# Will this change to a Trainium2 kernel pass its check?

The kernel runs 3 model parts in a row (llama1b, internvit, internlm) on the 8 cores of one Trainium2 chip. It is written with Tile and Bass and kept as a source tree under src/, which a build step joins into one file. The check builds it, runs it in the instruction-level simulator with the race detector on, and compares the outputs with a reference. The source before the change passes.

## The change

~~~diff
--- a/src/common/output.py
+++ b/src/common/output.py
@@ -14,7 +14,7 @@
     def span(self, of, key):
         at, blocks, half = self.parts[key]
         return of[at : at + blocks * P, 1024 * half : 1024 * half + 1024]
-    def stage(self, y, key, ready, rank):
+    def stage(self, y, key, ready):
         kit, x, n = self.kit, self.exchanges[key], self.parts[key][1]
         yield ready
         bank = yield from kit.bank((P, n, P), BF16)
--- a/src/internvit/run.py
+++ b/src/internvit/run.py
@@ -78,5 +78,5 @@
         yield event
     kit.arena.split([4, 6])
     for i, cols in enumerate(config.SPANS):
-        weave.add(f"output 1 {i}", s.rows[1].stage(y[:, cols], i, done[i], (7,)), (7,))
+        weave.add(f"output 1 {i}", s.rows[1].stage(y[:, cols], i, done[i]), (12, i))
 
--- a/src/llama1b/run.py
+++ b/src/llama1b/run.py
@@ -138,6 +138,6 @@
     weave.set(s.vectors_made)
     for g in G:
         for half in range(2):
-            part = s.rows[0].stage(s.y[:, half, config.tokens(g)], (g, half), s.y_ready[half][g], (7,))
-            weave.add(f"output 0 {g} {half}", part, (7,))
+            part = s.rows[0].stage(s.y[:, half, config.tokens(g)], (g, half), s.y_ready[half][g])
+            weave.add(f"output 0 {g} {half}", part, (12, g))
 
~~~

## Review

The diff drops the rank parameter from stage in src/common/output.py and changes the priority given to weave.add from (7,) to (12, i) or (12, g). Does the body of stage in output.py still use rank, and what does it wait for and issue?

~~~text
$ cat -n src/common/output.py | sed -n '1,60p'
1	from src.common import costs
2	from src.common.costs import DMA, PE, POOL, mm
3	from src.common.exchange import Exchange
4	from src.common.kit import BF16, P
5	from src.common.matmul import transposes
6	from src.common.stream import size_of
7	def buffers(prefix, blocks, first, last, copies=4):
8	    return {prefix + "nat": (256 * blocks, first, last, copies)}
9	class Rows:
10	    def __init__(self, kit, prefix, out, parts):
11	        self.kit, self.prefix, self.out, self.parts = kit, prefix, out, parts
12	        self.rows = kit.nc.dram_tensor(prefix + "rows", list(out.shape), BF16, addr_space="Shared")
13	        self.exchanges = {key: Exchange(self.span(self.rows, key).rearrange("(b p) (r c) -> p b r c", p=P, r=8)) for key in parts}
14	    def span(self, of, key):
15	        at, blocks, half = self.parts[key]
16	        return of[at : at + blocks * P, 1024 * half : 1024 * half + 1024]
17	    def stage(self, y, key, ready, rank):
18	        kit, x, n = self.kit, self.exchanges[key], self.parts[key][1]
19	        yield ready
20	        bank = yield from kit.bank((P, n, P), BF16)
21	        nat = yield from kit.take(self.prefix + "nat", [P, n, P])
22	        yield PE, mm(P * n)
23	        transposes(kit, bank, [y[:, b * P : b * P + P] for b in range(n)])
24	        yield from kit.copy(nat[:], bank[:], n * P, 2)
25	        bank.give()
26	        yield DMA, size_of(nat) * 4 / costs.SEND_RATE
27	        yield POOL, 0.1
28	        x.send(nat[:], queued=True, repeat="R p b c -> S p b R c")
29	        nat.give(x)
30	        yield x.landed
31	        yield DMA, size_of(self.span(self.out, key)) / costs.COPY_RATE
32	        kit.nc.sync.dma_start(out=self.span(self.out, key), in_=self.span(self.rows, key), max_dma_last_dim=2048)
~~~

The body of stage at output.py:18-32 never reads rank, and it takes a bank, a nat slot, sends with queued=True and then waits for x.landed. The changed signature raises the question of callers: which lines of src/ call stage or weave.add, and with which rank tuples?

~~~text
$ grep -rnE '\.stage\(|weave\.add\(|\.add\(f?"|rank' src
src/internvit/config.py:24:        vec.add("vit_" + v, ins[f"internvit_{v}"][:], FB if v == "b_up" else 1)
src/internvit/config.py:26:        vec.add("vit_" + v, ins[f"internvit_{v}"][:], KB)
src/internvit/mlp.py:25:def stage(kit, span, rank, w, fold, folded, h, stats_of, x_mid, y, recv, done):
src/internvit/mlp.py:31:    kit.weave.add(f"v spread {span}", kit.weave.then(stats.spread(), spread), (1, span))
src/internvit/mlp.py:34:    yield from kit.weave.all(rank, [("v up", up(kit, fold, h.out, stats, spread, hid, f, n)) for f in range(cfg.FB)])
src/internvit/mlp.py:37:    yield from kit.weave.all(rank, [("v down", down(kit, w, hid, part, d, n)) for d in range(0, 8, 2)])
src/internvit/run.py:20:    yield from enter.stage(kit, prefix, part, part, span, stat, h_out, stats_of)
src/internvit/run.py:31:        weave.add(f"v enter {i}", entered(kit, s, "v0_", x, i, stats[i], hs[i], stats_of), (1, i))
src/internvit/run.py:35:    weave.add("v load qkv", chained(load_qkv, load_o), (10, 0))
src/internvit/run.py:38:    weave.add("v fold qkv", weave.then(fold.stage(), folded), (4,))
src/internvit/run.py:43:    weave.add("v load mlp", chained(load_up, load_down, lm_weights.quarters(s.lm_gate_up, range(4))), (10, 1))
src/internvit/run.py:46:    weave.add("v fold up", weave.then(fold_up.stage(), folded_up), (4,))
src/internvit/run.py:50:        weave.add(f"v qkv {i}", weave.then(qkv.stage(kit, i, hs[i], stats_of, fold, folded, qkv_t), projected[i]), (2, i))
src/internvit/run.py:51:    weave.add("l last half", llama_run.last_half(kit, s), (8,))
src/internvit/run.py:64:        weave.add(f"v attn {i}", weave.then(attn.stage(kit, i, qkv_t, mix, mixes[i], fold_qkv.plus[:, 2:3]), over[i]), (2, i))
src/internvit/run.py:68:    weave.add("lm load 1", load_halves, (10, 2))
src/internvit/run.py:73:        weave.add(f"v out {i}", out_proj.stage(kit, i, w, mixes[i], x, x_mid, stats[i], hs[i], s.mixed[i], stats_of), (1, i))
src/internvit/run.py:74:        one = mlp.stage(kit, i, (3, i), w, fold, folded, hs[i], stats_of, x_mid, y, recv[i], done[i])
src/internvit/run.py:75:        weave.add(f"v mlp {i}", after(over, one) if i else one, (3, i))
src/internvit/run.py:81:        weave.add(f"output 1 {i}", s.rows[1].stage(y[:, cols], i, done[i], (7,)), (7,))
src/internvit/out_proj.py:22:    yield from enter.stage(kit, "v1_", x_mid[:, cols], h[:], span, stat, h_out, stats_of)
src/internvit/qkv.py:35:    kit.weave.add(f"v spread {span}", kit.weave.then(stats.spread(), spread), (1, span))
src/schedule.py:30:    kit.weave.add("loads", llama_run.loads(kit, s), (0,))
src/schedule.py:31:    kit.weave.add("llama", llama_run.controller(kit, s), (0,))
src/schedule.py:32:    kit.weave.add("vit", vit_run.controller(kit, s), (0,))
src/schedule.py:33:    kit.weave.add("lm", lm_run.controller(kit, s), (0,))
src/internlm/mlp.py:53:    kit.weave.add("lm factors", kit.weave.then(factors(kit, stats, half), ready), (1, 9))
src/internlm/weights.py:22:    rank = nc.vector.partition_id()
src/internlm/weights.py:24:    nc.vector.tensor_copy(out[:, bass.ds(rank, 1), :], kit.consts.ident[:].unsqueeze(1))
src/common/output.py:17:    def stage(self, y, key, ready, rank):
src/common/kit.py:15:        self.rank = None
src/common/kit.py:27:        return bass.ds(self.rank * size + block * CORES * size, size)
src/common/weave.py:34:    def __init__(self, name, stage, rank, at):
src/common/weave.py:35:        self.name, self.stage, self.rank = name, stage, rank
src/common/weave.py:51:    def add(self, name, stage, rank):
src/common/weave.py:52:        self.streams.append(Stream(name, stage, rank, self.now))
src/common/weave.py:83:    def all(self, rank, stages):
src/common/weave.py:87:            self.add(name, self.then(stage, ends[-1]), rank)
src/common/weave.py:95:            times = [(t, s.rank, i) for i, s in enumerate(self.streams) if (t := s.time(self.engines)) is not None]
src/common/vectors.py:17:            self.add(f"{name}{m}", vector[self.kit.own(m)])
(64 lines in all)
~~~

The print stopped at 40 of 64 lines; in it, run.py:81 of internvit is the caller of Rows.stage, weave.py:51 takes rank and weave.py:95 compares ranks beside times. Later callers are not yet shown. What do streams on blocked conditions do in weave.py?

~~~text
$ cat -n src/common/weave.py | sed -n '1,80p'
1	from src.common.costs import AFTER, DMA, SEND_END, SEND_START
2	class Event:
3	    def __init__(self):
4	        self.time, self.engine = None, None
5	class Ring:
6	    def __init__(self, slots, start=0.0):
7	        self.free = [(start, s) for s in slots]
8	        self.moves = {}
9	    def take(self):
10	        self.free.sort(key=lambda x: x[0])
11	        return self.free.pop(0)[1]
12	    def put(self, time, slot):
13	        if slot in self.moves:
14	            self.moves.pop(slot).got(time, slot)
15	        else:
16	            self.free.append((time, slot))
17	    def move(self, slots, to, new):
18	        move = Move(set(slots), to, new)
19	        for s in slots:
20	            self.moves[s] = move
21	        free, self.free = self.free, []
22	        for time, slot in free:
23	            self.put(time, slot)
24	class Move:
25	    def __init__(self, missing, to, new):
26	        self.missing, self.to, self.new, self.time = missing, to, new, 0.0
27	    def got(self, time, slot):
28	        self.missing.discard(slot)
29	        self.time = max(self.time, time)
30	        if not self.missing:
31	            for s in self.new:
32	                self.to.put(self.time, s)
33	class Stream:
34	    def __init__(self, name, stage, rank, at):
35	        self.name, self.stage, self.rank = name, stage, rank
36	        self.end, self.engine, self.wants = at, None, None
37	    def time(self, engines):
38	        w = self.wants
39	        if w is None:
40	            return self.end
41	        if isinstance(w, Event):
42	            return None if w.time is None else max(self.end, w.time)
43	        if isinstance(w, Ring):
44	            return max(self.end, min(t for t, _ in w.free)) if w.free else None
45	        return max(self.end + (0.0 if self.engine in (None, w[0]) else AFTER[self.engine]), engines[w[0]])
46	class Weave:
47	    def __init__(self):
48	        self.now, self.streams, self.log, self.current = 0.0, [], [], None
49	        self.engines = {e: 0.0 for e in AFTER}
50	        self.busy = dict.fromkeys(AFTER, 0.0)
51	    def add(self, name, stage, rank):
52	        self.streams.append(Stream(name, stage, rank, self.now))
53	    def advance(self, engine, cost):
54	        self.engines[engine] = self.now = self.engines[engine] + cost
55	    def set(self, event, after=0.0):
56	        event.time, event.engine = self.now + after, self.current and self.current.engine
57	    def queue(self, event, cost):
58	        start = max(self.now + SEND_START, self.engines[DMA])
59	        self.engines[DMA] = start + cost
60	        event.time, event.engine = start + cost + SEND_END, None
61	    def give(self, ring, slot):
62	        ring.put(self.now, slot)
63	    def step(self, s, time):
64	        self.now, w, sent = time, s.wants, None
65	        self.current = s
66	        if isinstance(w, Ring):
67	            sent = w.take()
68	        elif isinstance(w, tuple):
69	            s.engine, cost = w
70	            self.engines[s.engine] = self.now = time + cost
71	            self.busy[s.engine] += cost
72	        elif isinstance(w, Event) and w.time > s.end:
73	            s.engine = w.engine
74	        s.end = self.now
75	        try:
76	            s.wants = s.stage.send(sent)
77	        except StopIteration:
78	            self.streams.remove(s)
79	            self.log.append((self.now, s.name))
80	    def sooner(self, costs, shy=()):
~~~

Weave steps streams by estimated time, and weave.py:37-45 gives None to a stream whose Event or Ring is not ready. The selection at weave.py:95 is still unread past line 80. From that line: is rank a pure tie-break?

~~~text
$ cat -n src/common/weave.py | sed -n '80,125p'
80	    def sooner(self, costs, shy=()):
81	        shy = dict(shy)
82	        return min(costs.items(), key=lambda c: max(self.now, self.engines[c[0]]) + c[1] + shy.get(c[0], 0.0))
83	    def all(self, rank, stages):
84	        ends = []
85	        for name, stage in stages:
86	            ends.append(Event())
87	            self.add(name, self.then(stage, ends[-1]), rank)
88	        for end in ends:
89	            yield end
90	    def then(self, stage, event):
91	        yield from stage
92	        self.set(event)
93	    def run(self):
94	        while self.streams:
95	            times = [(t, s.rank, i) for i, s in enumerate(self.streams) if (t := s.time(self.engines)) is not None]
96	            assert times, f"waiting for ever: {[s.name for s in self.streams]}"
97	            t, _, i = min(times)
98	            self.step(self.streams[i], t)
~~~

The send at output.py:28 goes through the Exchange imported at output.py:3, and output.py:30 waits for x.landed before the copy at line 32. How does Exchange.send queue its work, who sets landed, and does anything there depend on the order of sends across streams?

~~~text
$ cat -n src/common/exchange.py | sed -n '1,70p'
1	from contextlib import ExitStack
2	from src.common import costs
3	from src.common.kit import ALL, F32
4	from src.common.weave import Event
5	class Exchange:
6	    def __init__(self, out):
7	        self.out, self.landed, self.opened = out, Event(), Event()
8	        self.epochs = self.cc = self.sem = None
9	    def send(self, in_, queued=False, **pattern):
10	        kit = self.epochs.kit
11	        inc = self.cc.remote_dma_broadcast_einops(self.out, in_, remote_sem=self.sem, **pattern)
12	        self.cc.wait_inc(self.sem, inc, acquire=[self.out])
13	        self.epochs.close(self.cc)
14	        size = 4 if in_.dtype == F32 else 2
15	        for s in in_.shape:
16	            size *= s
17	        kit.weave.queue(self.landed, 0.0 if queued else size * (8 if "repeat" in pattern else 1) / costs.SEND_RATE)
18	class Epochs:
19	    def __init__(self, kit, exchanges):
20	        self.kit, self.count, self.free, self.n, self.stack = kit, exchanges, None, 0, None
21	    def close(self, cc=None):
22	        if self.stack and cc in (None, self.cc):
23	            if cc is None:
24	                self.cc.wait_entry_barrier(synchronizes=self.outs)
25	            self.stack.close()
26	            self.stack = None
27	    def open(self, *exchanges):
28	        self.close()
29	        self.outs, self.stack = [x.out for x in exchanges], ExitStack()
30	        new, self.n = self.count if self.free is None else 0, self.n + 1
31	        opened = self.kit.tc.collective(replica_groups=ALL, shared_outs=self.outs, sems=new, stream=f"epoch{self.n}")
32	        self.cc = self.stack.enter_context(opened)
33	        if self.free is None:
34	            self.free = list(self.cc.sems)
35	        for x in exchanges:
36	            x.epochs, x.cc, x.sem = self, self.cc, self.free.pop(0)
37	            self.kit.weave.set(x.opened)
~~~

weave.py:95-98 takes the smallest (time, rank, index), so rank decides among streams held by one busy engine; exchange.py:10-13 needs epochs and cc set by open, and send calls close, which closes an open epoch if the exchange belongs to it (line 22). Hazards: banks or nat slots held longer, nat bytes given onward, send order against epochs. Where do kit.take and bank place them?

~~~text
$ cat -n src/common/kit.py | sed -n '1,80p'
1	import concourse.bass as bass
2	from concourse import mybir
3	from src.common import costs
4	BF16 = mybir.dt.bfloat16
5	F32 = mybir.dt.float32
6	P = 128
7	CORES = 8
8	ALL = [list(range(CORES))]
9	OP = mybir.AluOpType
10	ACT = mybir.ActivationFunctionType
11	X = mybir.AxisListType.X
12	class Kit:
13	    def __init__(self, tc, ins, outs):
14	        self.tc, self.nc, self.ins, self.outs = tc, tc.nc, ins, outs
15	        self.rank = None
16	    def tile(self, name, shape, dtype=BF16):
17	        return self.arena.tile(name, shape, dtype)
18	    def take(self, name, shape, dtype=BF16):
19	        return self.arena.take(name, shape, dtype)
20	    def bank(self, shape=(P, 512), dtype=F32, ring="any"):
21	        return self.arena.bank(ring, list(shape), dtype)
22	    def copy(self, out, ps, n, speed=1, shy=0.3):
23	        got = self.weave.sooner({"ACT": costs.act(n), "DVE": costs.dve(n, speed)}, {"DVE": shy})
24	        yield got
25	        (self.nc.scalar.copy if got[0] == "ACT" else self.nc.vector.tensor_copy)(out, ps)
26	    def own(self, block, size=P):
27	        return bass.ds(self.rank * size + block * CORES * size, size)
~~~

The third hunk changes the rank of the output 0 streams at llama1b run.py:138-143, and exchange.py:27-37 opens exchanges elsewhere, not in stage itself. What stands around that hunk: which epochs are opened there, and which streams come before the outputs?

~~~text
$ cat -n src/llama1b/run.py | sed -n '78,145p'
78	    vit.add_vectors(kit.vec, ins)
79	    kit.weave.set(s.vectors_loaded, 3.0)
80	def own(kit, s, nat):
81	    yield s.turned[1]
82	    yield from enter.turn_own(kit, nat, s.x_own)
83	    yield from kit.vec.finish()
84	def hidden(kit, s, g, h):
85	    if g:
86	        yield s.projected[2] if g == 1 else s.opened_m
87	        yield s.hidden_done[g - 1]
88	    yield from mlp.hidden(kit, s, g, h, s.hid[g])
89	    kit.weave.set(s.hidden_done[g])
90	def first_half(kit, s, g):
91	    yield s.hidden_done[g]
92	    yield s.opened_m
93	    while len(s.down) < 2:
94	        yield DMA, 0.5
95	    yield from half_down(kit, s, g, 0, s.recv0[g], (1, 3, g))
96	    if g < 2:
97	        yield from half_down(kit, s, g, 1, s.recv1[g], (6, g))
98	def half_down(kit, s, g, half, recv, rank):
99	    part = yield from kit.take("l_part", [P, 8, config.N])
100	    yield from mlp.down(kit, s.down[half], s.hid[g]["hid"], part)
101	    yield POOL, 0.1
102	    recv.send(part[:], rearrange="R p S t -> S p R t")
103	    part.give(recv)
104	    kit.weave.add(f"finish {half} {g}", mlp.finish(kit, s, g, half, recv), rank)
105	def last_half(kit, s):
106	    yield from half_down(kit, s, 2, 1, s.recv1[2], (8,))
107	    kit.weave.set(s.down_free)
108	def controller(kit, s):
109	    weave = kit.weave
110	    mix = [Exchange(kit.tile("l_mix_all", [P, 8, 2, config.N])[:]) for _ in range(2)]
111	    stat = [received(kit, "l_stat", config.N) for _ in range(3)]
112	    hs = [Exchange(kit.tile(f"l_h_all{g}", [P, 8, 2, config.N])[:]) for g in range(2)]
113	    yield POOL, 0.3
114	    kit.epochs.open(*mix, *stat[:2], *hs, *s.rows[0].exchanges.values(), *s.rows[1].exchanges.values())
115	    mix.append(Exchange(None))
116	    hs.append(Exchange(None))
117	    for g in G:
118	        weave.add(f"attn {g}", attn.stage(kit, s, g, mix[g]), (2, g))
119	        weave.add(f"out {g}", weave.then(out_proj.stage(kit, s, g, mix[g], stat[g], hs[g]), s.out_done[g]), (1, g))
120	    for g in G:
121	        weave.add(f"hidden {g}", hidden(kit, s, g, hs[g]), (5, g, 1))
122	        weave.add(f"first half {g}", first_half(kit, s, g), (5, g, 0))
123	    yield s.projected[2]
124	    kit.arena.pair_up([(4, 5), (6, 7)])
125	    yield s.out_done[0]
126	    yield s.out_done[1]
127	    mix[2].out = kit.arena.again("l_mix_all", 0, [P, 8, 2, config.N])[:]
128	    hs[2].out = kit.tile("l_h_all2", [P, 8, 2, config.N])[:]
129	    yield POOL, 0.3
130	    kit.epochs.open(mix[2], stat[2], hs[2])
131	    yield s.out_done[2]
132	    kit.arena.split([4, 6])
133	    yield s.vectors_loaded
134	    yield from kit.vec.finish()
135	    s.y = kit.tile("l_y", [P, 2, config.T])
136	    s.recv0 = [Exchange(kit.tile(f"l_recv0{g}", [P, 8, config.N])[:]) for g in G]
137	    s.recv1 = [Exchange(kit.tile("l_recv1", [P, 8, config.N])[:]) for _ in G]
138	    weave.set(s.vectors_made)
139	    for g in G:
140	        for half in range(2):
141	            part = s.rows[0].stage(s.y[:, half, config.tokens(g)], (g, half), s.y_ready[half][g], (7,))
142	            weave.add(f"output 0 {g} {half}", part, (7,))
~~~

The grep placed the loads stream at schedule.py:30 and three controllers at schedule.py:31-33, and exchange.py:19 shows epochs built from a count. What do the lines of schedule.py set up?

~~~text
$ cat -n src/schedule.py | sed -n '1,60p'
1	from src.common import consts, vectors
2	from src.common.arena import Arena, merge
3	from src.common.exchange import Epochs
4	from src.common.output import Rows
5	from src.common.stream import Stream
6	from src.common.weave import Weave
7	from src.internlm import plan as lm_plan
8	from src.internlm import run as lm_run
9	from src.internvit import config as vit
10	from src.internvit import plan as vit_plan
11	from src.internvit import run as vit_run
12	from src.llama1b import plan
13	from src.llama1b import run as llama_run
14	def run(kit):
15	    buffers = merge(consts.BUFFERS, vectors.BUFFERS, plan.BUFFERS, vit_plan.BUFFERS, lm_plan.BUFFERS)
16	    fixed = {**plan.FIXED, **lm_plan.FIXED}
17	    with kit.tc.tile_pool(name="arena", bufs=1) as pool, kit.tc.psum_pool(name="banks", bufs=1) as psum:
18	        kit.weave = Weave()
19	        kit.arena = Arena(kit.weave, pool, psum, buffers, fixed)
20	        with kit.tc.manual_schedule():
21	            stages(kit)
22	def stages(kit):
23	    kit.epochs = Epochs(kit, 52)
24	    kit.stream = Stream(kit, 12)
25	    s = llama_run.start(kit)
26	    s.rows = [
27	        Rows(kit, "l_out_", kit.outs[0], {(g, half): (256 * g, 2, half) for g in range(3) for half in range(2)}),
28	        Rows(kit, "v_out_", kit.outs[1], {i: (c.start, (c.stop - c.start) // 128, 0) for i, c in enumerate(vit.SPANS)}),
29	    ]
30	    kit.weave.add("loads", llama_run.loads(kit, s), (0,))
31	    kit.weave.add("llama", llama_run.controller(kit, s), (0,))
32	    kit.weave.add("vit", vit_run.controller(kit, s), (0,))
33	    kit.weave.add("lm", lm_run.controller(kit, s), (0,))
34	    kit.weave.run()
~~~

schedule.py:14-34 shows manual_schedule, fixed buffers and one Weave; kit.py:18-21 sends take and bank to Arena; run.py:114 opens both Rows exchanges in the first epoch, which closes the hazard of an unopened send. Nat slots and banks stay open. How does arena.py free a slot, hand bytes onward and split banks?

~~~text
$ cat -n src/common/arena.py | sed -n '1,80p'
1	import random
2	from src.common.kit import BF16, F32
3	from src.common.weave import Ring
4	SBUF = 212800
5	BANK = 2048
6	def merge(*tables):
7	    out = {}
8	    for t in tables:
9	        assert not out.keys() & t.keys(), out.keys() & t.keys()
10	        out |= t
11	    return out
12	def pack(buffers, fixed, order):
13	    placed, out = [], {}
14	    def put(name, at):
15	        size, first, last, _ = buffers[name]
16	        placed.append((at, at + size, first, last))
17	        out.setdefault(name, []).append(at)
18	    for name, at in fixed.items():
19	        for one in at if isinstance(at, list) else [at]:
20	            put(name, one)
21	    for name in order:
22	        size, first, last, _ = buffers[name]
23	        busy = sorted((a, b) for a, b, f, l in placed if f <= last and first <= l)
24	        at = 0
25	        for a, b in busy:
26	            if at + size <= a:
27	                break
28	            at = max(at, b)
29	        put(name, at)
30	    return out, max(b for _, b, _, _ in placed)
31	def place(buffers, fixed):
32	    names = [n for n, b in buffers.items() if n not in fixed for _ in range(b[3])]
33	    weight = {n: b[0] * (b[2] - b[1] + 1) for n, b in buffers.items()}
34	    for seed in range(400):
35	        shake = random.Random(seed).random
36	        order = sorted(names, key=lambda n: -weight[n] * (1 + (shake() if seed else 0.0)))
37	        out, top = pack(buffers, fixed, order)
38	        if top <= SBUF:
39	            return out
40	    raise AssertionError(f"the plan does not fit; the last order needs {top} bytes")
41	class Held:
42	    def __init__(self, arena, ring, slot, tile):
43	        self.arena, self.ring, self.slot, self.tile = arena, ring, slot, tile
44	        self.shape = tile.shape
45	    def __getitem__(self, key):
46	        return self.tile[key]
47	    def give(self, after=None):
48	        if after is None:
49	            self.arena.weave.give(self.ring, self.slot)
50	        else:
51	            self.ring.put(after.landed.time, self.slot)
52	class Arena:
53	    def __init__(self, weave, pool, psum, buffers, fixed):
54	        self.weave, self.pool, self.psum = weave, pool, psum
55	        self.sizes = {n: ((b[0] + 31) // 32 * 32, *b[1:]) for n, b in buffers.items()}
56	        self.at = place(self.sizes, fixed)
57	        self.rings = {n: Ring(at) for n, at in self.at.items()}
58	        self.banks, self.count = {"any": Ring(range(8)), "pair": Ring(())}, 0
59	    def make(self, name, offset, shape, dtype):
60	        size = 4 if dtype == F32 else 2
61	        for s in shape[1:]:
62	            size *= s
63	        assert size <= self.sizes[name][0], (name, size)
64	        self.count += 1
65	        return self.pool.tile(shape, dtype, name=f"{name}_{self.count}", offset=offset)
66	    def tile(self, name, shape, dtype):
67	        return self.make(name, self.rings[name].take(), shape, dtype)
68	    def again(self, name, copy, shape, dtype=BF16):
69	        return self.make(name, self.at[name][copy], shape, dtype)
70	    def take(self, name, shape, dtype):
71	        ring = self.rings[name]
72	        slot = yield ring
73	        return Held(self, ring, slot, self.make(name, slot, shape, dtype))
74	    def pair_up(self, pairs):
75	        for a, b in pairs:
76	            self.banks["any"].move((a, b), self.banks["pair"], [a])
77	    def split(self, firsts):
78	        for a in firsts:
79	            self.banks["pair"].move((a,), self.banks["any"], [a, a + 1])
80	    def bank(self, ring, shape, dtype):
~~~

arena.py:21-29 shares bytes by planned first and last phases, and arena.py:66-73 makes a tile without waiting for another buffer's holder, so delayed outputs could meet later tiles over nat or y. Following l_out_, v_out_ and y from the diff: which phases do the plans give those buffers, and who waits on y_ready?

~~~text
$ grep -rnE '"[lv]_y"|"[lv]_out_"|output\.buffers|[^a-z_]buffers\(|FIXED|y_ready|LAST|"l_recv|"v_recv|down_free|rows\[' src
src/internvit/plan.py:7:    return out | norm.buffers(prefix, WIDEST, first, last, 1, True, copies=1 if prefix == "v0_" else 2)
src/internvit/plan.py:27:    **{f"v_recv{s}": (2 * 8 * width(s), V2, LM, 1) for s in range(3)},
src/internvit/plan.py:28:    "v_y": (2 * T, V2, LM, 1),
src/internvit/plan.py:29:    **attention.buffers("v_", HEADS, TB, V2, V2, 4),
src/internvit/plan.py:32:    **output.buffers("v_out_", 2, LM, LM),
src/internvit/run.py:18:    yield s.y_ready[0][span]
src/internvit/run.py:52:    for event in [*projected, s.down_free, *s.y_ready[1]]:
src/internvit/run.py:61:    recv = [Exchange(kit.tile(f"v_recv{i}", [P, 8, config.width(i)])[:]) for i in SPANS]
src/internvit/run.py:69:    x_mid, y = kit.tile("v_x_mid", [P, config.T], F32), kit.tile("v_y", [P, config.T])
src/internvit/run.py:81:        weave.add(f"output 1 {i}", s.rows[1].stage(y[:, cols], i, done[i], (7,)), (7,))
src/schedule.py:16:    fixed = {**plan.FIXED, **lm_plan.FIXED}
src/schedule.py:27:        Rows(kit, "l_out_", kit.outs[0], {(g, half): (256 * g, 2, half) for g in range(3) for half in range(2)}),
src/schedule.py:28:        Rows(kit, "v_out_", kit.outs[1], {i: (c.start, (c.stop - c.start) // 128, 0) for i, c in enumerate(vit.SPANS)}),
src/internlm/plan.py:5:FIXED = {f"m_{n}{q}": at + q * QUARTER for n, at in (("gate", 0), ("up", 32768)) for q in range(4)}
src/internlm/plan.py:6:FIXED |= {"m_down0": 65536, "m_down1": 81920}
src/internlm/plan.py:23:    **norm.buffers("m_", T, LM, LM, 1, False),
src/common/norm.py:21:def buffers(prefix, width, first, last, blocks, mean, copies=1):
src/common/output.py:7:def buffers(prefix, blocks, first, last, copies=4):
src/common/attention.py:5:def buffers(prefix, heads, blocks, first, last, copies=4):
src/llama1b/mlp.py:59:    kit.weave.set(s.y_ready[half][g])
src/llama1b/plan.py:5:FIXED = {f"l_{n}{q}": at + q * QUARTER for n, at in (("gate", 0), ("up", 32768)) for q in range(4)}
src/llama1b/plan.py:6:FIXED |= {"l_down0": 65536, "l_down1": 81920, "l_x": [32768 + QUARTER + 4096 * i for i in range(6)]}
src/llama1b/plan.py:47:    "l_recv00": (2 * 8 * N, M, M2, 1),
src/llama1b/plan.py:48:    "l_recv01": (2 * 8 * N, M, M2, 1),
src/llama1b/plan.py:49:    "l_recv02": (2 * 8 * N, M, V, 1),
src/llama1b/plan.py:50:    "l_recv1": (2 * 8 * N, M, V, 3),
src/llama1b/plan.py:51:    "l_y": (2 * 2 * T, M, LM, 1),
src/llama1b/plan.py:52:    **attention.buffers("l_", HEADS, TB, A, B),
src/llama1b/plan.py:53:    **norm.buffers("l_", N, A, M2, 2, False),
src/llama1b/plan.py:54:    **output.buffers("l_out_", 2, M, LM),
src/llama1b/enter.py:28:    kit.nc.scalar.activation(squares[:], x[:], ACT.Square, accum_out=rows[:, :1])
src/llama1b/enter.py:30:    yield from power(kit, rows[:, 1:], rows[:, :1], 1, 1.0 / cfg.D, cfg.EPS)
src/llama1b/enter.py:31:    out[b] = rows[:, 1:]
src/llama1b/run.py:14:        self.y_ready = [[Event() for _ in G] for _ in range(2)]
src/llama1b/run.py:16:        self.opened_m, self.down_free, self.y1_made, self.last_loads = (Event() for _ in range(4))
src/llama1b/run.py:107:    kit.weave.set(s.down_free)
src/llama1b/run.py:114:    kit.epochs.open(*mix, *stat[:2], *hs, *s.rows[0].exchanges.values(), *s.rows[1].exchanges.values())
src/llama1b/run.py:135:    s.y = kit.tile("l_y", [P, 2, config.T])
src/llama1b/run.py:136:    s.recv0 = [Exchange(kit.tile(f"l_recv0{g}", [P, 8, config.N])[:]) for g in G]
src/llama1b/run.py:137:    s.recv1 = [Exchange(kit.tile("l_recv1", [P, 8, config.N])[:]) for _ in G]
(41 lines in all)
~~~

l_y, l_out_ nat, v_y and v_out_ nat are planned to phase LM (llama1b plan.py:51 and 54, internvit plan.py:28 and 32), so what lies past LM decides the bytes. Following LM, again and split from printed lines: is LM the last phase, and who reuses bytes, moves banks or opens epochs?

~~~text
$ grep -rnE 'LM.* = |\bagain\(|pair_up\(|\.split\(|epochs\.(open|close)|ring="pair"|"pair"|bank\(|range\([0-9]+\)$' src
src/internvit/mlp.py:8:    bank = yield from kit.bank()
src/internvit/mlp.py:19:    bank = yield from kit.bank((P, 2, 256))
src/internvit/mlp.py:41:    bank = yield from kit.bank()
src/internvit/fold.py:13:        bank = yield from kit.bank()
src/internvit/fold.py:26:        bank = yield from kit.bank()
src/internvit/run.py:27:    kit.epochs.open(*s.recv0, *s.recv1, *stats, *hs)
src/internvit/run.py:57:    kit.arena.pair_up([(4, 5), (6, 7)])
src/internvit/run.py:66:    kit.epochs.open(*mixes, *stats, *hs, *recv)
src/internvit/run.py:79:    kit.arena.split([4, 6])
src/internvit/out_proj.py:10:    bank = yield from kit.bank()
src/internvit/qkv.py:12:    bank = yield from kit.bank()
src/internvit/qkv.py:24:    bank = yield from kit.bank()
src/internlm/mlp.py:40:        banks.append((yield from kit.bank()))
src/internlm/mlp.py:58:    bank = yield from kit.bank((P, cfg.FB, T), BF16)
src/internlm/mlp.py:65:    bank = yield from kit.bank()
src/internlm/mlp.py:78:    bank = yield from kit.bank()
src/internlm/run.py:10:    kit.epochs.open(*ex.values())
src/common/norm.py:45:            bank = yield from kit.bank()
src/common/norm.py:66:        bank = yield from kit.bank((P, kinds, nb))
src/common/norm.py:88:        bank = yield from kit.bank()
src/common/output.py:20:        bank = yield from kit.bank((P, n, P), BF16)
src/common/kit.py:20:    def bank(self, shape=(P, 512), dtype=F32, ring="any"):
src/common/kit.py:21:        return self.arena.bank(ring, list(shape), dtype)
src/common/arena.py:58:        self.banks, self.count = {"any": Ring(range(8)), "pair": Ring(())}, 0
src/common/arena.py:68:    def again(self, name, copy, shape, dtype=BF16):
src/common/arena.py:74:    def pair_up(self, pairs):
src/common/arena.py:76:            self.banks["any"].move((a, b), self.banks["pair"], [a])
src/common/arena.py:79:            self.banks["pair"].move((a,), self.banks["any"], [a, a + 1])
src/common/arena.py:80:    def bank(self, ring, shape, dtype):
src/common/sections.py:12:) = range(10)
src/common/vectors.py:21:        bank = yield from kit.bank((P, P), BF16)
src/common/attention.py:31:        s = yield from (kit.bank() if keys <= 512 else kit.bank((P, 1024), F32, "pair"))
src/common/attention.py:45:        tp = yield from kit.bank((P, keys // P, P), BF16)
src/common/attention.py:55:        o = yield from kit.bank((P, self.heads, P))
src/common/exchange.py:13:        self.epochs.close(self.cc)
src/build.py:31:            out |= {(a.asname or a.name).split(".")[0] for a in n.names}
src/build.py:50:            ours = isinstance(n, ast.ImportFrom) and (n.level or (n.module or "").split(".")[0] == "src")
src/build.py:51:            ours = ours or isinstance(n, ast.Import) and any(a.name.split(".")[0] == "src" for a in n.names)
src/build.py:101:                    short = (a.asname or a.name).split(".")[0]
src/build.py:111:            line = self.text.split("\n")[n.lineno - 1].encode()
(58 lines in all)
~~~

Those lines did not show whether LM is last: sections.py:12 only closes a range(10). They show no again or epochs.open naming y or nat, with internlm run.py:10 opening the LM epoch, though 18 lines were cut. From sections.py:12: which names end that list, and which events hold the LM controller back?

~~~text
$ grep -rnE '^ +[A-Z0-9]+,?( +#.*)?$|^ +([A-Z0-9]+, *)+[A-Z0-9]*,?$|sections import|last_loads|y1_made|yield s\.|opened_m|epochs\.open\(\*ex' src
src/internvit/plan.py:2:from src.common.sections import LM, M, M2, V, V2, W
src/internvit/run.py:18:    yield s.y_ready[0][span]
src/internvit/run.py:23:    yield s.vectors_made
src/internvit/run.py:28:    weave.set(s.opened_m)
src/internvit/run.py:32:    yield s.hidden_done[1]
src/internvit/run.py:39:    yield s.hidden_done[2]
src/internvit/run.py:76:    weave.set(s.y1_made)
src/internlm/plan.py:2:from src.common.sections import LM, V, V2
src/internlm/run.py:4:    yield s.y1_made
src/internlm/run.py:10:    kit.epochs.open(*ex.values())
src/internlm/run.py:11:    yield s.y1_ready[0]
src/common/sections.py:2:    START,
src/common/sections.py:3:    A,
src/common/sections.py:4:    B,
src/common/sections.py:5:    M,
src/common/sections.py:6:    M2,
src/common/sections.py:7:    V,
src/common/sections.py:8:    V2,
src/common/sections.py:9:    W,
src/common/sections.py:10:    LM,
src/common/sections.py:11:    END,
src/common/consts.py:3:from src.common.sections import END, START
src/common/vectors.py:2:from src.common.sections import END, M, START
src/llama1b/attn.py:6:    yield s.projected[g]
src/llama1b/plan.py:2:from src.common.sections import A, B, LM, M, M2, START, V
src/llama1b/run.py:16:        self.opened_m, self.down_free, self.y1_made, self.last_loads = (Event() for _ in range(4))
src/llama1b/run.py:68:        yield s.turned[g]
src/llama1b/run.py:71:        yield s.projected[g]
src/llama1b/run.py:81:    yield s.turned[1]
src/llama1b/run.py:86:        yield s.projected[2] if g == 1 else s.opened_m
src/llama1b/run.py:87:        yield s.hidden_done[g - 1]
src/llama1b/run.py:91:    yield s.hidden_done[g]
src/llama1b/run.py:92:    yield s.opened_m
src/llama1b/run.py:123:    yield s.projected[2]
src/llama1b/run.py:125:    yield s.out_done[0]
src/llama1b/run.py:126:    yield s.out_done[1]
src/llama1b/run.py:131:    yield s.out_done[2]
src/llama1b/run.py:133:    yield s.vectors_loaded
src/llama1b/out_proj.py:19:    yield s.wo.landed
src/llama1b/qkv.py:24:    yield s.q_folded
(42 lines in all)
~~~

The lines showed LM at sections.py:10 with END alone after it, and the LM controller held by y1_made and y1_ready at internlm run.py:4 and 11. Fixed byte life, slot return and bank return are read; the lowering in lib/, arena.bank and the body of the LM stages are not. Does the delayed output work pass the check?

## Verdict

1. The change drops an argument that output.py:18-32 never reads, and moves the output streams from rank (7,) to (12, i) or (12, g). The rows[ grep printed 40 of 41 lines; the missing one fits llama1b run.py:141, so no stale caller is likely.
2. Rank enters only at weave.py:95-98, after time. Outputs now yield to busy engines' other streams, including (8,) and (10, n) work. Events still hold: y_ready or done before the bank (output.py:19), landed before the copy (line 30).
3. Bytes: arena.py:66-73 does not wait for another buffer's user, so lateness could be dangerous. l_y, v_y and both nat rings last through LM (llama1b plan.py:51, 54; internvit plan.py:28, 32). After LM stands END (sections.py:10-11), and arena.py:23 lets no overlapping phase share bytes.
4. Slots: after send, nat returns at a time already set (exchange.py:17, arena.py:51), and the bank returns after the copy. A holder waits for engines or nat, so a Weave cycle is not indicated. arena.bank and the LM bank holders were not read: weighed as open, low.
5. Exchanges: llama1b run.py:114 opens all Rows exchanges early, each with its own semaphore (exchange.py:36). Late sends close no newer epoch (line 22). Cross-core ordering in lib/ was not read: open, low.
6. The weightiest risk, late reads of reused bytes, is closed. Likely passes.

Forecast: passes.

## The check

~~~text
tile_stack_llama1b_internvit_internlm.py: 41 modules, 1741 lines
Relative error of output 0 in the simulator: 4.237e-03
Relative error of output 1 in the simulator: 5.208e-03
Relative error of output 2 in the simulator: 6.766e-03
1 passed
~~~

## What the pass rests on

The changed kernel passed with errors of at most 6.766e-03. The life of l_y, v_y and the nat rings through LM is the choice that lateness leans on. Following the LM lines of the earlier grep: which LM buffers are there?

~~~text
$ cat -n src/internlm/plan.py | sed -n '1,45p'
1	from src.common import norm
2	from src.common.sections import LM, V, V2
3	from src.internlm.config import D, FB, FF, KB, T
4	QUARTER = 2 * KB * FF // 4
5	FIXED = {f"m_{n}{q}": at + q * QUARTER for n, at in (("gate", 0), ("up", 32768)) for q in range(4)}
6	FIXED |= {"m_down0": 65536, "m_down1": 81920}
7	BUFFERS = {
8	    **{f"m_{n}{q}": (QUARTER, V, LM, 1) for n in ("gate", "up") for q in range(4)},
9	    "m_down0": (2 * FB * 1024, V2, LM, 1),
10	    "m_down1": (2 * FB * 1024, V2, LM, 1),
11	    "m_place": (2 * 8 * 128, LM, LM, 1),
12	    "m_h_own": (2 * 2 * T, LM, LM, 1),
13	    "m_h_all": (2 * KB * T, LM, LM, 1),
14	    "m_silu": (4 * 512, LM, LM, 1),
15	    "m_hid": (2 * FF, LM, LM, 1),
16	    "m_hidT": (2 * FB * T, LM, LM, 1),
17	    "m_part": (2 * D, LM, LM, 1),
18	    "m_recv": (2 * D, LM, LM, 1),
19	    "m_total": (512, LM, LM, 1),
20	    "m_y": (2 * D, LM, LM, 1),
21	    "m_stat": (4 * T, LM, LM, 1),
22	    "m_r": (12, LM, LM, 1),
23	    **norm.buffers("m_", T, LM, LM, 1, False),
24	}
~~~

The LM controller is held on y1_made at internlm run.py:4. What does the LM controller wait for from the earlier models?

~~~text
$ cat -n src/internlm/run.py | sed -n '1,45p'
1	from src.common.costs import POOL
2	from src.internlm import mlp, weights
3	def controller(kit, s):
4	    yield s.y1_made
5	    for event in s.mixed:
6	        yield event
7	    place = yield from weights.placement(kit)
8	    ex = mlp.exchanges(kit)
9	    yield POOL, 0.3
10	    kit.epochs.open(*ex.values())
11	    yield s.y1_ready[0]
12	    x, out = s.y1[:, : mlp.T], {}
13	    stats = yield from mlp.enter(kit, x, ex)
14	    yield from mlp.hidden(kit, s.lm_gate_up, ex["h"], stats, out)
15	    yield from mlp.down(kit, s.lm_down, out["hidT"], x, place, ex)
~~~

The grep showed l_y at llama1b plan.py:51 with life M to LM and the l_out_ nat ring at line 54. What is the exact text of those lines, and which other long-lived buffers and fixed offsets stand beside them?

~~~text
$ cat -n src/llama1b/plan.py | sed -n '1,60p'
1	from src.common import attention, norm, output
2	from src.common.sections import A, B, LM, M, M2, START, V
3	from src.llama1b.config import FB, HEADS, KB, N, T, TB
4	QUARTER = 2 * KB * 1024 // 4
5	FIXED = {f"l_{n}{q}": at + q * QUARTER for n, at in (("gate", 0), ("up", 32768)) for q in range(4)}
6	FIXED |= {"l_down0": 65536, "l_down1": 81920, "l_x": [32768 + QUARTER + 4096 * i for i in range(6)]}
7	BUFFERS = {
8	    **{f"l_gate{q}": (QUARTER, START, M2, 1) for q in range(4)},
9	    **{f"l_up{q}": (QUARTER, A if q else START, M2, 1) for q in range(4)},
10	    "l_down0": (2 * FB * 1024, B, V, 1),
11	    "l_down1": (2 * FB * 1024, B, V, 1),
12	    "l_wq": (2 * KB * 256, START, A, 1),
13	    "l_wk": (2 * KB * 64, START, START, 1),
14	    "l_wv": (2 * KB * 64, START, START, 1),
15	    "l_wkv": (2 * KB * 128, START, A, 1),
16	    "l_wo": (2 * KB * 256, START, B, 1),
17	    "l_g_a": (2 * KB, START, START, 1),
18	    "l_gain": (4 * KB, START, A, 1),
19	    "l_x": (4096, START, START, 6),
20	    "l_row": (8, START, A, 6),
21	    "l_turned": (4 * N, START, A, 2),
22	    "l_hT": (2 * KB * N, START, A, 2),
23	    "l_square": (2 * KB * 128, START, A, 1),
24	    "l_nat": (2 * TB * 256, START, START, 1),
25	    "l_tab": (2 * T, START, A, 2),
26	    "l_tab_raw": (2 * TB * 32, START, START, 2),
27	    "l_tab_nat": (2 * TB * 128, START, START, 2),
28	    "l_x_own": (2 * 2 * T, START, B, 1),
29	    "l_raw": (2 * N, START, A, 3),
30	    "l_turn": (4 * N, START, A, 4),
31	    "l_q": (2 * HEADS * T, START, B, 1),
32	    "l_k": (2 * T, START, B, 1),
33	    "l_v": (2 * T, START, B, 1),
34	    "l_mix": (2 * 2 * N, A, B, 2),
35	    "l_mix_all": (2 * KB * N, START, B, 2),
36	    "l_x_mid": (4 * 2 * T, START, V, 1),
37	    "l_h_own": (2 * 2 * N, A, B, 2),
38	    "l_stat": (4 * N, START, M2, 3),
39	    "l_h_all0": (2 * KB * N, START, M, 1),
40	    "l_h_all1": (2 * KB * N, START, M, 1),
41	    "l_h_all2": (2 * KB * N, B, M2, 1),
42	    "l_hid0": (2 * FB * N, A, M, 1),
43	    "l_hid1": (2 * FB * N, B, V, 1),
44	    "l_hid2": (2 * FB * N, M, V, 1),
45	    "l_silu": (8 * N, A, M2, 1),
46	    "l_part": (2 * 8 * N, M, V, 2),
47	    "l_recv00": (2 * 8 * N, M, M2, 1),
48	    "l_recv01": (2 * 8 * N, M, M2, 1),
49	    "l_recv02": (2 * 8 * N, M, V, 1),
50	    "l_recv1": (2 * 8 * N, M, V, 3),
51	    "l_y": (2 * 2 * T, M, LM, 1),
52	    **attention.buffers("l_", HEADS, TB, A, B),
53	    **norm.buffers("l_", N, A, M2, 2, False),
54	    **output.buffers("l_out_", 2, M, LM),
55	}
~~~

l_y is one line, plan.py:51, with life M to LM; internlm plan.py:8-23 lists mostly LM buffers, some from V or V2. internvit run.py:52 waits on y_ready[1]. From that line: which V2 tiles are made?

~~~text
$ cat -n src/internvit/run.py | sed -n '48,81p'
48	    projected = [Event() for _ in SPANS]
49	    for i in SPANS:
50	        weave.add(f"v qkv {i}", weave.then(qkv.stage(kit, i, hs[i], stats_of, fold, folded, qkv_t), projected[i]), (2, i))
51	    weave.add("l last half", llama_run.last_half(kit, s), (8,))
52	    for event in [*projected, s.down_free, *s.y_ready[1]]:
53	        yield event
54	    yield from attended(kit, s, w, fold, fold_up, folded_up, qkv_t, x)
55	def attended(kit, s, w, fold_qkv, fold, folded, qkv_t, x):
56	    weave = kit.weave
57	    kit.arena.pair_up([(4, 5), (6, 7)])
58	    mix = kit.tile("v_mix", [P, 1, config.T])
59	    mixes = [Exchange(kit.tile(f"v_mix_all{i}", [P, config.KB, config.width(i)])[:]) for i in SPANS]
60	    stats, hs = enter.exchanges(kit, "v1_")
61	    recv = [Exchange(kit.tile(f"v_recv{i}", [P, 8, config.width(i)])[:]) for i in SPANS]
62	    over = [Event() for _ in SPANS]
63	    for i in SPANS:
64	        weave.add(f"v attn {i}", weave.then(attn.stage(kit, i, qkv_t, mix, mixes[i], fold_qkv.plus[:, 2:3]), over[i]), (2, i))
65	    yield POOL, 0.3
66	    kit.epochs.open(*mixes, *stats, *hs, *recv)
67	    s.lm_down, load_halves = lm_weights.down(kit)
68	    weave.add("lm load 1", load_halves, (10, 2))
69	    x_mid, y = kit.tile("v_x_mid", [P, config.T], F32), kit.tile("v_y", [P, config.T])
70	    done, stats_of = [Event() for _ in SPANS], {}
71	    s.y1, s.y1_ready = y, done
72	    for i in SPANS:
73	        weave.add(f"v out {i}", out_proj.stage(kit, i, w, mixes[i], x, x_mid, stats[i], hs[i], s.mixed[i], stats_of), (1, i))
74	        one = mlp.stage(kit, i, (3, i), w, fold, folded, hs[i], stats_of, x_mid, y, recv[i], done[i])
75	        weave.add(f"v mlp {i}", after(over, one) if i else one, (3, i))
76	    weave.set(s.y1_made)
77	    for event in over:
78	        yield event
79	    kit.arena.split([4, 6])
80	    for i, cols in enumerate(config.SPANS):
81	        weave.add(f"output 1 {i}", s.rows[1].stage(y[:, cols], i, done[i]), (12, i))
~~~

The V2 tiles follow internvit run.py:52 and arena.py:65 passes each its own offset to pool.tile. How a failure shows depends on what Tile does when a tile overlaps one still used later in program order: a slot wait, a release, or a stale read. Which lines of lib/concourse speak of that?

~~~text
$ grep -rnE 'manual_schedule|offset.*overlap|overlap.*(tile|release)|released.*(tile|read)|waiting for tile slot|after (it|release)' lib/concourse
(library or docs, not printed)
~~~

internvit run.py:52-69 makes v_mix, v_mix_all, v_recv, v_x_mid and v_y once the events of line 52 (projected, down_free and y_ready[1]) have come, v_x_mid and v_y after the yield of line 65, while streams on rank (12, g) may still owe their transposes of l_y. Does the kernel fail when l_y's planned life ends at V?

The life of l_y through LM at llama1b plan.py:51 keeps arena.py:23 from giving its bytes to a V2 or LM buffer while the deprioritised output 0 streams still have to transpose it. arena.py:66-73 adds no wait for another buffer's user. With the life ended at V, a V2, W or LM tile is likely placed over l_y and made before the last output 0 stream reads it. That tile's slot would wait for the release of l_y, whose last reader stands later in engine order, so the build likely stops in Tile's scheduler.

~~~diff
--- a/src/llama1b/plan.py
+++ b/src/llama1b/plan.py
@@ -48,7 +48,7 @@
     "l_recv01": (2 * 8 * N, M, M2, 1),
     "l_recv02": (2 * 8 * N, M, V, 1),
     "l_recv1": (2 * 8 * N, M, V, 3),
-    "l_y": (2 * 2 * T, M, LM, 1),
+    "l_y": (2 * 2 * T, M, V, 1),
     **attention.buffers("l_", HEADS, TB, A, B),
     **norm.buffers("l_", N, A, M2, 2, False),
     **output.buffers("l_out_", 2, M, LM),
~~~

Deadlock at the build: Tile's scheduler likely reports a V2 or LM tile waiting for its slot until l_y is released, while the transposes of l_y for output 0 stand behind that tile's users.

~~~text
tile_stack_llama1b_internvit_internlm.py: 41 modules, 1741 lines
E   concourse.bass_interp.DeadlockException: Deadlock detected!
E   Tile v1_h_own_540_3650 (needed by I-3671, InstTensorCopy from src/internvit/out_proj.py:21) is waiting for a slot of tag 'offset=186368 bytes=256 bufs=1 align_bytes=32' of pool 'arena' (bufs=1); live tiles on the bytes of that tag's free slots: l_y_307_1791.
E   If tiles on the same bytes must be live at the same time, give one of them other bytes, for example with offset= or a larger ring window.
Core 0 deadlocked waiting for tile slot v1_h_own_540_3650 (space=SB, bytes=32768, tag=Some("offset=186368 bytes=256 bufs=1 align_bytes=32_arena_95")) in I-3671
(cores stuck: [0]; every core's waits and its program are in check.log)
1 failed
~~~

## Why

At weave.py:95-98 rank decides between streams of equal time, and the waits in Rows.stage stay: ready at output.py:19, landed at output.py:30. l_y is planned from M through LM (llama1b plan.py:51), and arena.py:23-29 places a buffer off the bytes of already placed ones with an overlapping life. So planned, the changed kernel passed. With that life ended at V, the build deadlocked in Tile's scheduler: v1_h_own_540_3650, needed at out_proj.py:21, waited for a slot whose bytes the live l_y_307_1791 held. The runs do not isolate rank: the shorter life was not run with (7,), and the message names no reader of l_y, so the output 0 streams are not shown to have kept it live.

In these runs, l_y planned through LM held, and l_y ending at V left a later tile waiting on its bytes.

Read before the verdict: src/common/output.py:1-60, src/common/weave.py:1-80, src/common/weave.py:80-125, src/common/exchange.py:1-70, src/common/kit.py:1-80, src/llama1b/run.py:78-145, src/schedule.py:1-60, src/common/arena.py:1-80.
